# Will this change to a Trainium2 kernel pass its check?

The kernel runs 3 model parts in a row (glmedge, zamba, falcon3) on the 8 cores of one Trainium2 chip. It is written with Tile and Bass and kept as a source tree under src/, which a build step joins into one file. The check builds it, runs it in the instruction-level simulator with the race detector on, and compares the outputs with a reference. The source before the change passes.

## The change

~~~diff
--- a/src/common/ctx.py
+++ b/src/common/ctx.py
@@ -8,7 +8,7 @@
         engines = (nc.tensor, nc.scalar, nc.vector, nc.gpsimd)
         self.lanes = [Lane(tc, eng, name) for eng, name in zip(engines, ("pe", "act", "dve", "pool"))]
         self.pe, self.act, self.dve, self.pool = self.lanes
-        self.sp, self.now, self.held = nc.sync, None, set()
+        self.sp, self.now, self.held, self.qkv = nc.sync, None, set(), {}
         self.arena = Arena(nc, stack)
         self.stream = Stream(self)
         self.mm = Ring(self, self.arena.banks[0:4])
--- a/src/falcon3/hand.py
+++ b/src/falcon3/hand.py
@@ -2,7 +2,7 @@
 from src.common.types import ALU, F32, P
 from src.falcon3 import config as c
 def hand(k):
-    t, x, pay, bank = k.t, k.t("res3")[:, 0, :], k.t("pay3"), k.tr.hold(k.pe)
+    t, x, pay, bank = k.t, k.t("res30")[:], k.t("pay3"), k.tr.hold(k.pe)
     cols = bank.f32[:, 0:64].rearrange("p (j i) -> p j i", j=2)
     rows = bank.f32[0 : c.SEQ, 64:320]
     k.pe.wait(*k.now.get("res30"))
--- a/src/falcon3/out.py
+++ b/src/falcon3/out.py
@@ -10,7 +10,7 @@
     k.pe.wait(ready)
     for ch in range(c.CHUNKS):
         k.pe.matmul(y, lhsT=mix[:, ch, :], rhs=t("wo3")[:, ch, :], start=ch == 0, stop=False)
-    full = k.pe.tick(k.pe.matmul(y, lhsT=t("pick")[:], rhs=t("res3")[:, 0, :], start=False, stop=True))
+    full = k.pe.tick(k.pe.matmul(y, lhsT=t("pick")[:], rhs=t("res30")[:], start=False, stop=True))
     k.dve.wait(full)
     ready = k.dve.tick(k.dve.tensor_copy(t("y3s")[:], y))
     bank.free(ready)
--- a/src/falcon3/plan.py
+++ b/src/falcon3/plan.py
@@ -15,19 +15,19 @@
     a.place("h3g", m.G_3 + 9216, [P, 8, 80])
     a.place("y3g", m.G_3 + 10496, [c.SEQ, 8, 256])
     o = m.W_Z2
-    a.place("own3", o, [c.SEQ, 2, 512])
     for i in range(2):
-        a.place(f"turn{i}", o + 2048 + i * 2048, [c.SEQ, 4, P], F32)
-    a.place("qr", o + 6144, [c.SEQ, c.G, 2, P])
-    a.place("kr", o + 7168, [c.SEQ, 2, P])
-    a.place("p3", o + 7680, [P, 272], F32)
-    a.place("p3n", o + 8768, [P, 272])
-    a.place("mix3", o + 9312, [P, c.HD])
-    a.place("vn", o + 9824, [c.MINE, c.HD])
-    a.place("q3s", o + 10336, [c.SEQ, 512])
-    a.place("y3s", o + 11360, [c.SEQ, 256])
-    a.place("m3s", o + 11872, [P, 64])
-    a.place("m3c", o + 12000, [P, c.CHUNKS, c.SEQ])
+        a.place(f"turn{i}", o + i * 3072, [c.SEQ, 6, P], F32)
+    a.place("own3", o + 6144, [c.SEQ, 2, P])
+    a.place("qr", o + 6656, [c.SEQ, c.G, 2, P])
+    a.place("kr", o + 7680, [c.SEQ, 2, P])
+    a.place("p3", o + 8192, [P, 272], F32)
+    a.place("p3n", o + 9280, [P, 272])
+    a.place("mix3", o + 9824, [P, c.HD])
+    a.place("vn", o + 10336, [c.MINE, c.HD])
+    a.place("q3s", o + 10848, [c.SEQ, 512])
+    a.place("y3s", o + 11872, [c.SEQ, 256])
+    a.place("m3s", o + 12384, [P, 64])
+    a.place("m3c", o + 12512, [P, c.CHUNKS, c.SEQ])
     o = m.A8
     a.place("qall", o, [P, 2, c.TILES, 32])
     a.place("kTn", o + 1376, [P, 2, c.MINE])
--- a/src/falcon3/qkv.py
+++ b/src/falcon3/qkv.py
@@ -15,25 +15,22 @@
     bank.free(ready)
     k.last("q3s", ready)
 def turned(k):
-    t, own = k.t, k.t("own3")
-    ready = k.dve.tick(k.dve.tensor_copy(own[:], t("q3g")[:, bass.ds(k.dve_id // 2 * 2, 2), :]))
+    t, pair = k.t, lambda lane_id: bass.ds(lane_id // 2 * 2, 2)
+    v = k.pool.tick(k.pool.tensor_copy(t("own3")[:], t("q3g")[:, pair(k.pool_id), 384:512]))
+    src = t("q3g")[:, pair(k.dve_id), 0:384].rearrange("p g (h e) -> p g h e", h=3)
+    parts = []
+    for i, name in enumerate(("cos3", "sin3")):
+        parts.append(t(f"turn{i}")[:].rearrange("p (g h) e -> p g h e", h=3))
+        for g in range(2):
+            wide = t(name)[:].unsqueeze(1).broadcast_to([c.SEQ, 3, P])
+            ready = k.dve.tick(k.dve.tensor_tensor(parts[i][:, g], src[:, g], wide, ALU.mult))
+    (cos, sin), qr, kr = parts, t("qr"), t("kr")
     k.dve.wait(ready)
-    ready = turn(k, t("qr")[:], own[:, :, 0:256].rearrange("p g (h e) -> p g h e", h=2))
-    k.dve.wait(ready)
-    ready = turn(k, t("kr")[:].unsqueeze(1), own[:, :, 256:384].unsqueeze(1))
-    k.now.post("turned", ready)
-def turn(k, out, src):
-    g, parts = src.shape[1], []
-    for i, name in enumerate(("cos3", "sin3")):
-        part = k.t(f"turn{i}")[:, 0 : 2 * g, :].rearrange("p (g h) e -> p g h e", h=2)
-        for j in range(g):
-            wide = k.t(name)[:].unsqueeze(1).broadcast_to([c.SEQ, 2, P])
-            ready = k.dve.tick(k.dve.tensor_tensor(part[:, j], src[:, j], wide, ALU.mult))
-        parts.append(part)
-    k.dve.wait(ready)
-    cos, sin = parts
-    k.dve.tensor_tensor(out[:, :, 0, :], cos[:, :, 0, :], sin[:, :, 1, :], ALU.subtract)
-    return k.dve.tick(k.dve.tensor_tensor(out[:, :, 1, :], cos[:, :, 1, :], sin[:, :, 0, :], ALU.add))
+    k.dve.tensor_tensor(qr[:, :, 0, :], cos[:, :, 0, :], sin[:, :, 1, :], ALU.subtract)
+    k.dve.tensor_tensor(qr[:, :, 1, :], cos[:, :, 1, :], sin[:, :, 0, :], ALU.add)
+    k.dve.tensor_tensor(kr[:, 0, :], cos[:, 0, 2, :], sin[:, 1, 2, :], ALU.subtract)
+    ready = k.dve.tick(k.dve.tensor_tensor(kr[:, 1, :], cos[:, 1, 2, :], sin[:, 0, 2, :], ALU.add))
+    k.now.post("turned", ready, v)
 def columns(k):
     t, half, bank = k.t, k.t("half")[:], k.tr.hold(k.pe)
     q = bank.f32[:, 0:64].rearrange("p (e g b) -> p e g b", e=2, g=2)
@@ -44,7 +41,7 @@
         for g in range(2):
             k.pe.matmul(q[:, e, g, :], lhsT=t("qr")[:, g, e, :], rhs=half, start=True, stop=True)
         k.pe.matmul(kn[:, e, :], lhsT=t("kr")[:, e, :], rhs=half, start=True, stop=True)
-    full = k.pe.tick(k.pe.matmul(v, lhsT=half, rhs=t("own3")[:, :, 384:512], start=True, stop=True))
+    full = k.pe.tick(k.pe.matmul(v, lhsT=half, rhs=t("own3")[:], start=True, stop=True))
     k.dve.wait(full)
     k.dve.tensor_copy(t("kTn")[:], kn)
     diag = t("qbd")[:].rearrange("p e j (i s) -> p e j i s", s=c.STEP)
--- a/src/glmedge/down.py
+++ b/src/glmedge/down.py
@@ -10,12 +10,12 @@
 def leave(k, b):
     total, ready = partial.total_dve(k, k.t(f"recv{b}"))
     k.last(f"recv{b}", ready)
-    x2 = k.t("res2")[:, b, :]
+    x2 = k.t(f"res2{b}")[:]
     k.dve.wait(ready)
-    ready = k.dve.tick(k.dve.tensor_tensor(x2, total, k.t("res1")[:, b, :], ALU.add))
+    ready = k.dve.tick(k.dve.tensor_tensor(x2, total, k.t(f"res1{b}")[:], ALU.add))
     k.now.post("tree read", ready)
     k.now.post(f"res2{b}", ready)
 def pack(k, b):
-    x2 = k.t("res2")[:, b, :]
+    x2 = k.t(f"res2{b}")[:]
     payload.fill(k, f"pay{b}", x2, x2, k.t("gains")[:, 18:20], *k.now.get(f"res2{b}"))
 
--- a/src/glmedge/plan.py
+++ b/src/glmedge/plan.py
@@ -36,8 +36,9 @@
         a.place(f"probn{i}", at + 3072, [P, 2, 384])
         a.place(f"probT{i}", at + 4608, [P, 2, 3, P])
     a.place("x_sl", m.A7, [P, 3, c.SLICE])
-    a.place("res1", m.A7 + 1536, [P, 3, c.SLICE], F32)
-    a.place("res2", m.A7 + 4608, [P, 3, c.SLICE])
+    for b in range(c.BLOCKS):
+        a.place(f"res1{b}", m.A7 + 1536 + b * 1024, [P, c.SLICE], F32)
+        a.place(f"res2{b}", m.A7 + 4608 + b * 512, [P, c.SLICE])
     s = m.A8 + 3168
     for i, name in enumerate([f"r{n}{b}" for n in range(1, 5) for b in range(3)] + ["soft0", "soft1", "ss4", "r5", "soft3"]):
         a.place(name, s + 32 * i, [P, 8], F32)
--- a/src/glmedge/project.py
+++ b/src/glmedge/project.py
@@ -7,12 +7,12 @@
         mm = k.pe.matmul(bank.f32[:, 0 : c.SLICE], lhsT=mix[:, ch // 2, ch % 2, :], rhs=t("wo1")[:, ch, :], start=ch == 0, stop=ch == c.CHUNKS - 1)
     full = k.pe.tick(mm)
     k.dve.wait(full)
-    x1 = t("res1")[:, b, :]
+    x1 = t(f"res1{b}")[:]
     ready = k.dve.tick(k.dve.tensor_tensor(x1, bank.f32[:, 0 : c.SLICE], t("x_sl")[:, b, :], ALU.add))
     bank.free(ready)
     k.pool.wait(ready, *k.now.get(f"xb{b % 2} read"))
     k.now.post(f"xb{b}", k.pool.tick(k.pool.tensor_copy(t(f"xb{b % 2}")[:], x1)))
 def pack(k, b):
-    read = payload.fill(k, f"pay{b}", k.t("res1")[:, b, :], k.t(f"xb{b % 2}")[:], k.t("gains")[:, 16:18], *k.now.get(f"xb{b}"))
+    read = payload.fill(k, f"pay{b}", k.t(f"res1{b}")[:], k.t(f"xb{b % 2}")[:], k.t("gains")[:, 16:18], *k.now.get(f"xb{b}"))
     k.now.post(f"xb{b % 2} read", read)
 
--- a/src/glmedge/qkv.py
+++ b/src/glmedge/qkv.py
@@ -1,15 +1,18 @@
 from src.common.types import ACTF, ALU, P
 from src.glmedge import config as c
-def products(k, b):
-    t, hT = k.t, k.t(f"hT{b}")
-    bank = k.mm.hold(k.pe)
-    for ch in range(c.CHUNKS):
-        if ch % 8 == 0:
-            k.pe.wait(*k.now.get(f"hT{b} half{ch // 8}"))
-        mm = k.pe.matmul(bank.f32, lhsT=hT[:, ch, :], rhs=t(f"wqkv{ch // 8}")[:, ch % 8, :], start=ch == 0, stop=ch == c.CHUNKS - 1)
+def products(k, b, h):
+    hT, w = k.t(f"hT{b}"), k.t(f"wqkv{h}")
+    if h == 0:
+        k.qkv[b] = k.mm.hold(k.pe)
+    k.pe.wait(*k.now.get(f"hT{b} half{h}"))
+    for ch in range(8):
+        mm = k.pe.matmul(k.qkv[b].f32, lhsT=hT[:, 8 * h + ch, :], rhs=w[:, ch, :], start=h == ch == 0, stop=h == 1 and ch == 7)
     full = k.pe.tick(mm)
-    k.last("wqkv0", full)
-    k.last("wqkv1", full)
+    k.last(f"wqkv{h}", full)
+    if h:
+        split(k, b, k.qkv[b], full)
+def split(k, b, bank, full):
+    t = k.t
     r = t(f"r1{b}")[:, 0:1]
     heads, qkb = bank.f32[:, 0:384].rearrange("p (h e) -> p h e", h=3), t(f"qkb{b % 2}")
     k.act.wait(full, *k.now.get(f"r1{b}"), *k.now.get("rot0 read"))
--- a/src/schedule.py
+++ b/src/schedule.py
@@ -33,7 +33,7 @@
     k.sp_id, k.pool_id, k.dve_id = k.sp.partition_id(), k.pool.partition_id(), k.dve.partition_id()
     issue = k.stream.issue
     issue("constants", load.constants(k), k.act)
-    issue("loads1", [*load.block(k, 0), *load.attention(k, 0), *load.attention(k, 1), *load.block(k, 1), *load.block(k, 2)])
+    issue("loads1", [*load.block(k, 0), *load.attention(k, 0), *load.block(k, 1), *load.block(k, 2), *load.attention(k, 1)])
     issue("loads2", [*load.out(k), *load.residual(k), *load.ffn(k, 0), *load.ffn(k, 1)])
     consts.build(k)
     qkv.double(k)
@@ -48,12 +48,13 @@
         for b in BLOCKS:
             do(enter.columns, b)
             do(enter.stats, b)
-        do(qkv.products, 0)
-        do(qkv.products, 1)
+            do(qkv.products, b, 0)
+        do(qkv.products, 0, 1)
+        do(qkv.products, 1, 1)
         do(qkv.columns, 0)
         do(attend.scores, 0)
         do(attend.weigh, 0)
-        do(qkv.products, 2)
+        do(qkv.products, 2, 1)
         do(qkv.columns, 1)
         do(attend.turn, 0)
         do(attend.scores, 1)
@@ -68,14 +69,13 @@
         do(attend.mix, 2)
     for b in BLOCKS:
         x.gather(t(f"mixg{b}")[:].rearrange("p r h t -> p r (h t)"), t(f"mixs{b}")[:].rearrange("p h t -> p (h t)"))
-    with section(k, "project") as do:
-        do(project.product, 0)
-        do(project.product, 1)
-        do(project.pack, 0)
-        do(project.product, 2)
-        do(project.pack, 1)
-        do(project.pack, 2)
-    for b in BLOCKS:
+    for b in BLOCKS:
+        with section(k, f"project{b}") as do:
+            if b == 0:
+                do(project.product, 0)
+            if b < 2:
+                do(project.product, b + 1)
+            do(project.pack, b)
         x.gather(t(f"x1g{b}")[:], t(f"pay{b}")[:])
     issue("loads3", [k.stream.hold("x1g1"), *load.down(k), *load2.constants(k), *load2.first(k), *load2.gate(k)])
     issue("loads4", [*load3.keys(k, 0), *load3.keys(k, 1)])
@@ -98,18 +98,18 @@
     for b in (0, 1):
         x.scatter(t(f"recv{b}")[:, :, 0:256], t(f"part{b % 2}")[:, :, 0:256])
     with section(k, "ffn2") as do:
+        do(ffn.half, 2, 1)
         do(down.leave, 0)
-        do(ffn.half, 2, 1)
         do(down.pack, 0)
         do(ffn.turn, 2, 1)
+        do(down.product, 2)
         do(down.leave, 1)
         do(down.pack, 1)
-        do(down.product, 2)
+    x.gather(t("x1g0")[:], t("pay0")[:])
+    x.scatter(t("recv2")[:, :, 0:256], t("part0")[:, :, 0:256])
+    x.gather(t("x1g1")[:], t("pay1")[:])
     for b in (0, 1):
-        x.gather(t(f"x1g{b}")[:], t(f"pay{b}")[:])
-    x.scatter(t("recv2")[:, :, 0:256], t("part0")[:, :, 0:256])
-    for b in (0, 1):
-        x.rows(0, b, t("res2")[:, b, :])
+        x.rows(0, b, t(f"res2{b}")[:])
     setup.start(k)
     setup3.constants(k)
     issue("loads5", [*load2.out(k), *load3.constants(k), *load3.products(k), *load3.out(k)])
@@ -149,75 +149,77 @@
         do(taps.columns, 1)
         do(steps.rows, 1)
         do(steps.values, 1)
-        do(inproj.values, 2)
         do(gate.out, 0)
     x.scatter(t("recv0")[:], t("part0")[:])
-    x.rows(0, 2, t("res2")[:, 2, :])
-    with section(k, "ssm1") as do:
+    x.rows(0, 2, t("res22")[:])
+    with section(k, "hand") as do:
+        do(inproj.values, 2)
         do(steps.widths, 2)
         do(scan.fades, 1, 0)
         do(scan.links, 1, 0)
         do(taps.weigh, 2)
+        do(gate.leave, 0)
+        do(hand.hand)
+    x.gather(t("h3g")[:], t("pay3")[:])
+    x.rows(1, 0, t("res30")[:])
+    with section(k, "products3") as do:
         do(inproj.gate, 2)
         do(steps.sums, 2)
         do(taps.shift, 2)
+        do(keys.keys, 0)
+        do(qkv3.products)
+    x.gather(t("q3g")[:], t("q3s")[:])
+    issue("loads6", [*load3.keys(k, 2), *load3.values(k)])
+    setup3.zeros(k)
+    with section(k, "ssm1") as do:
         do(scan.mix, 1, 0)
         do(scan.fades, 1, 1)
         do(scan.links, 1, 1)
-        do(keys.keys, 0)
         do(taps.columns, 2)
         do(steps.rows, 2)
+        do(keys.keys, 1)
         do(scan.mix, 1, 1)
         do(gate.combine, 1)
-        do(gate.leave, 0)
-        do(keys.keys, 1)
-        do(hand.hand)
-    x.gather(t("h3g")[:], t("pay3")[:])
-    x.rows(1, 0, t("res3")[:, 0, :])
-    issue("loads6", [*load3.keys(k, 2), *load3.keys(k, 3), *load3.values(k)])
-    with section(k, "ssm2") as do:
+        do(scan.fades, 2, 0)
+        do(scan.links, 2, 0)
         do(gate.turn, 1)
         do(steps.values, 2)
-        do(scan.fades, 2, 0)
-        do(scan.links, 2, 0)
         do(gate.out, 1)
     x.scatter(t("recv1")[:], t("part1")[:])
-    setup3.zeros(k)
+    issue("loads7", load3.keys(k, 3))
     for b in BLOCKS:
         x.store(0, b)
     with section(k, "scan2") as do:
         do(scan.mix, 2, 0)
         do(scan.fades, 2, 1)
         do(scan.links, 2, 1)
+        do(qkv3.turned)
         do(keys.keys, 2)
         do(scan.mix, 2, 1)
         do(scan.fades, 2, 2)
         do(scan.links, 2, 2)
-        do(qkv3.products)
+        do(qkv3.columns)
+        do(keys.keys, 3)
         do(scan.mix, 2, 2)
         do(gate.combine, 2)
-    x.gather(t("q3g")[:], t("q3s")[:])
-    with section(k, "last") as do:
-        do(keys.keys, 3)
+        do(attend3.scores)
         do(gate.turn, 2)
-        do(gate.leave, 1)
-        do(gate.out, 2)
-    x.scatter(t("recv2")[:], t("part0")[:])
-    x.rows(1, 1, t("res3")[:, 1, :])
-    for b in (0, 1):
-        x.store(1, b)
-    with section(k, "attention3") as do:
-        do(qkv3.turned)
-        do(qkv3.columns)
-        do(attend3.scores)
         do(attend3.turn)
         do(attend3.mix)
     x.gather(t("m3g")[:], t("m3s")[:])
-    with section(k, "out") as do:
+    with section(k, "out2") as do:
+        do(gate.out, 2)
+        do(gate.leave, 1)
+    x.scatter(t("recv2")[:], t("part0")[:])
+    x.rows(1, 1, t("res31")[:])
+    with section(k, "out3") as do:
+        do(out3.out)
+    x.gather(t("y3g")[:], t("y3s")[:])
+    for b in (0, 1):
+        x.store(1, b)
+    k.sp.dma_start(out=k.outs[2].rearrange("i (r f) -> i r f", r=8), in_=t("y3g")[:])
+    with section(k, "end") as do:
         do(gate.leave, 2)
-        do(out3.out)
-    x.rows(1, 2, t("res3")[:, 2, :])
-    x.gather(t("y3g")[:], t("y3s")[:])
+    x.rows(1, 2, t("res32")[:])
     x.store(1, 2)
-    k.sp.dma_start(out=k.outs[2].rearrange("i (r f) -> i r f", r=8), in_=t("y3g")[:])
 
--- a/src/zamba/gate.py
+++ b/src/zamba/gate.py
@@ -36,7 +36,7 @@
     bank, full = partial.total_pe(k, recv)
     k.last(f"recv{b}", full, factor)
     k.dve.wait(full, factor)
-    ready = k.dve.tick(k.dve.scalar_tensor_tensor(t("res3")[:, b, :], bank.f32[:, 0:256], r, t("res2")[:, b, :], ALU.mult, ALU.add))
+    ready = k.dve.tick(k.dve.scalar_tensor_tensor(t(f"res3{b}")[:], bank.f32[:, 0:256], r, t(f"res2{b}")[:], ALU.mult, ALU.add))
     bank.free(ready)
     k.now.post(f"res3{b}", ready)
 
--- a/src/zamba/plan.py
+++ b/src/zamba/plan.py
@@ -29,8 +29,9 @@
     a.place("vskip", m.A6 + 5632, [P, c.VAL], F32)
     a.place("mT", m.A7, [P, c.OCH, P])
     a.place("step", m.A7 + 1024, [P, 16, 8], F32)
-    a.place("res3", m.A7 + 1536, [P, 3, 256])
     a.place("dsp", m.A9 + 1024, [P, 3, 24])
     a.place("rsp", m.A9 + 1184, [P, 72])
     a.place("pg", m.A7 + 3072, [P, P])
+    for b in range(c.BLOCKS):
+        a.place(f"res3{b}", m.A7 + 1536 + b * 512, [P, 256])
 
~~~

## Review

The diff splits residual tiles, reorders sections and moves collectives. Which files exist under src, so that the memory map, the collectives and the section machinery can be found?

~~~text
$ wc -l src/*
    1 src/NAME
  206 src/build.py
   40 src/common/arena.py
   39 src/common/consts.py
   23 src/common/ctx.py
   21 src/common/exchange.py
   48 src/common/lanes.py
    2 src/common/loads.py
   15 src/common/norms.py
   31 src/common/partial.py
   19 src/common/payload.py
   15 src/common/plan.py
   27 src/common/stream.py
    8 src/common/types.py
   77 src/falcon3/attend.py
    7 src/falcon3/config.py
   17 src/falcon3/hand.py
   18 src/falcon3/keys.py
   15 src/falcon3/load.py
   17 src/falcon3/out.py
   40 src/falcon3/plan.py
   59 src/falcon3/qkv.py
   16 src/falcon3/setup.py
   59 src/glmedge/attend.py
    9 src/glmedge/config.py
   20 src/glmedge/down.py
   21 src/glmedge/enter.py
   40 src/glmedge/ffn.py
   29 src/glmedge/load.py
   53 src/glmedge/plan.py
   17 src/glmedge/project.py
   52 src/glmedge/qkv.py
   34 src/main.py
  222 src/schedule.py
    9 src/zamba/config.py
   41 src/zamba/gate.py
   39 src/zamba/inproj.py
   22 src/zamba/load.py
   35 src/zamba/plan.py
   47 src/zamba/scan.py
   10 src/zamba/setup.py
   60 src/zamba/steps.py
   40 src/zamba/taps.py
 1620 total
~~~

The listing showed src/common/arena.py with 40 lines. How does the arena place a tile, and does it guard bytes that two placed tiles share, or leave that to the plan?

~~~text
$ cat -n src/common/arena.py | sed -n '1,40p'
1	from concourse import mybir
2	from src.common.types import BF, F32, P
3	KB = 1024
4	BASE, SIZE = 16512, 212_800
5	class Arena:
6	    def __init__(self, nc, stack):
7	        self.nc, self.tensors, self.spans = nc, {}, {}
8	        left = nc._sbuf_addr_for_side("left")
9	        stack.enter_context(nc.sbuf_tensor("arena", [P, BASE - left + SIZE], mybir.dt.uint8))
10	        self.banks = [nc.alloc_psum_tensor(f"bank{i}", [P, 512], F32) for i in range(8)]
11	    def place(self, name, offset, shape, dtype=BF):
12	        size = 4 if dtype == F32 else 2
13	        for n in shape[1:]:
14	            size *= n
15	        assert offset % 32 == 0 and offset + size <= SIZE, (name, offset, size)
16	        assert name not in self.tensors, name
17	        self.spans[name] = (offset, offset + size)
18	        self.tensors[name] = self.nc.alloc_sbuf_tensor_at(name, list(shape), dtype, offset=BASE + offset)
19	        return self.tensors[name]
20	    def __getitem__(self, name):
21	        return self.tensors[name]
22	class Bank:
23	    def __init__(self, k, name, handle):
24	        self.k, self.name = k, name
25	        self.f32, self.bf = handle[:], handle[:].bitcast(BF)
26	    def free(self, *marks):
27	        self.k.last(self.name, *marks)
28	        self.k.held.discard(self.name)
29	class Ring:
30	    def __init__(self, k, banks):
31	        self.k, self.banks, self.turn = k, banks, 0
32	    def hold(self, lane):
33	        handle = self.banks[self.turn % len(self.banks)]
34	        self.turn += 1
35	        name = handle.name
36	        assert name not in self.k.held, f"{name} is still in use"
37	        self.k.held.add(name)
38	        self.k.now.used[name] = handle[:]
39	        lane.wait(*self.k.now.ends.get(name, ()))
40	        return Bank(self.k, name, handle)
~~~

The listing showed src/common/exchange.py with 21 lines. Which semaphores, queues and waits do gather, scatter, rows and store use?

~~~text
$ cat -n src/common/exchange.py | sed -n '1,21p'
1	from src.common.types import GROUP, RAW
2	class Exchange:
3	    def __init__(self, k, buffers, rounds):
4	        self.k, self.turn = k, 0
5	        self.cc = k.stack.enter_context(k.tc.collective(replica_groups=GROUP, shared_outs=buffers, sems=rounds))
6	    def send(self, out, src, **pattern):
7	        out, src = out.bitcast(RAW), src.bitcast(RAW)
8	        sem = self.cc.sems[self.turn]
9	        self.turn += 1
10	        inc = self.cc.remote_dma_broadcast_einops(out, src, remote_sem=sem, **pattern)
11	        self.cc.wait_inc(sem, inc, acquire=[out])
12	    def gather(self, out, mine):
13	        self.send(out, mine, repeat="R p f -> S p R f")
14	    def scatter(self, out, parts):
15	        self.send(out, parts, rearrange="R p S f -> S p R f")
16	    def rows(self, layer, b, mine):
17	        self.gather(self.k.y[layer][b], mine)
18	    def store(self, layer, b):
19	        out = self.k.outs[layer][b * 128 : (b + 1) * 128, :]
20	        rows = self.k.y[layer][b].rearrange("p r f -> r p f")
21	        self.k.sp.dma_start(out=out.rearrange("p (r f) -> r p f", r=8), in_=rows)
~~~

The listing showed src/common/lanes.py with 48 lines. How do a lane's tick and wait work, and how are the posted values kept?

~~~text
$ cat -n src/common/lanes.py | sed -n '1,48p'
1	from contextlib import contextmanager
2	class Lane:
3	    def __init__(self, tc, eng, name):
4	        self.eng, self.sem = eng, tc.alloc_semaphore(name)
5	        self.start()
6	    def __getattr__(self, name):
7	        return getattr(self.eng, name)
8	    def start(self):
9	        self.count, self.seen = 0, {}
10	    def tick(self, inst):
11	        inst.then_inc(self.sem, 1)
12	        self.count += 1
13	        return self, self.count
14	    def wait(self, *marks):
15	        for lane, count in filter(None, marks):
16	            if self.seen.get(id(lane), 0) < count:
17	                self.eng.wait_ge(lane.sem, count)
18	                self.seen[id(lane)] = count
19	class Section:
20	    def __init__(self, k):
21	        self.k, self.used, self.ends, self.spans, self.marks = k, {}, {}, {}, {}
22	        self.stage = set()
23	    def post(self, name, *marks):
24	        self.marks[name] = marks
25	    def get(self, name):
26	        return self.marks.get(name, ())
27	    def do(self, stage, *args):
28	        before, self.stage = [lane.count for lane in self.k.lanes], set()
29	        stage(self.k, *args)
30	        for name in self.stage:
31	            span = self.spans.setdefault(name, {})
32	            span.update((i, lane.count) for i, lane in enumerate(self.k.lanes) if lane.count > before[i])
33	    def ends_of(self, name):
34	        return self.ends.get(name) or [(self.k.lanes[i], count) for i, count in self.spans[name].items()]
35	@contextmanager
36	def section(k, name):
37	    for lane in k.lanes:
38	        lane.start()
39	    done, k.now = {}, Section(k)
40	    with k.tc.tile_critical(name=name, done=done):
41	        yield k.now.do
42	        for lane in k.lanes:
43	            if lane.count:
44	                done[lane.sem, lane.count] = []
45	        for tensor, whole in k.now.used.items():
46	            for lane, count in k.now.ends_of(tensor):
47	                done.setdefault((lane.sem, count), []).append(whole)
48	    k.now = None
~~~

arena.py lines 11-19 show placement at a raw offset with bounds and name checks, and no overlap check there. exchange.py lines 6-21 show every send taking the next semaphore, and lanes.py lines 23-34 and 36-47 show that marks live in one section and that its releases come from last marks or stage counts. The diff splits res3 in A7 and leaves other zamba tiles in place. Which zamba tiles share the bytes of W_Z2 with the falcon3 tiles?

~~~text
$ cat -n src/zamba/plan.py | sed -n '1,35p'
1	from src.common import plan as m
2	from src.common.types import F32, P
3	from src.zamba import config as c
4	def place(a):
5	    a.place("wv2", m.W_U1, [P, c.CHUNKS, c.VAL])
6	    a.place("ws2", m.W_U2, [P, c.CHUNKS, 136])
7	    a.place("wz2", m.W_Z2, [P, c.CHUNKS, c.VAL])
8	    for n in range(4):
9	        a.place(f"wo2{n}", m.W_O2 + n * 4096, [P, c.OCH, 512])
10	    o = m.CONST + 3328
11	    a.place("taps", o, [P, c.TAPS, c.WIDE])
12	    a.place("rows", o + 5120, [P, 3, 8])
13	    a.place("dtb", o + 5184, [P, 8], F32)
14	    a.place("decay", o + 5216, [P, 8], F32)
15	    a.place("skip", o + 5248, [P, 8], F32)
16	    a.place("m", o + 5376, [P, c.VAL], F32)
17	    a.place("mb", o + 7424, [P, c.VAL])
18	    a.place("link", o + 8448, [P, P])
19	    for i in range(2):
20	        a.place(f"tapped{i}", m.A3 + i * 5120, [P, c.TAPS, c.WIDE])
21	        a.place(f"fade{i}", m.A5 + i * 2048, [P, 8, P])
22	        a.place(f"mask{i}", m.A5 + 4096 + i * 2048, [P, 8, P])
23	        a.place(f"u{i}", m.A6 + i * 1280, [P, c.WIDE])
24	        a.place(f"sz{i}", m.A6 + 3584 + i * 1024, [P, c.VAL])
25	    a.place("pgT", m.A3 + 10240, [64, 2, 3, P])
26	    a.place("runT", m.A3 + 11776, [72, 3, P])
27	    a.place("vdt", m.A5 + 8192, [P, 3, 8, 64])
28	    a.place("val", m.A6 + 2560, [P, c.VAL])
29	    a.place("vskip", m.A6 + 5632, [P, c.VAL], F32)
30	    a.place("mT", m.A7, [P, c.OCH, P])
31	    a.place("step", m.A7 + 1024, [P, 16, 8], F32)
32	    a.place("res3", m.A7 + 1536, [P, 3, 256])
33	    a.place("dsp", m.A9 + 1024, [P, 3, 24])
34	    a.place("rsp", m.A9 + 1184, [P, 72])
35	    a.place("pg", m.A7 + 3072, [P, P])
~~~

The diff and the plan give four hazards: q3s in W_Z2 over wz2 in one section, PSUM banks held over more stages, marks lost between split sections, and rings rewritten in one section. The old order puts qkv3.products and inproj.gate 2 in different sections, and the change joins them. In falcon3/qkv.py, which engine writes q3s, and after which waits?

~~~text
$ cat -n src/falcon3/qkv.py | sed -n '1,59p'
1	from concourse import bass
2	from src.common import norms
3	from src.common.types import ACTF, ALU, P
4	from src.falcon3 import config as c
5	def products(k):
6	    t, x, bank = k.t, k.t("h3g"), k.mm.hold(k.pe)
7	    r = t("r5")[0 : c.SEQ, 0:1]
8	    factor = norms.gathered(k, r, x[0 : c.SEQ, :, 64:66], c.D, c.EPS)
9	    for ch in range(c.CHUNKS):
10	        j = ch % 2 * c.SEQ
11	        mm = k.pe.matmul(bank.f32[0 : c.SEQ, :], lhsT=x[:, ch // 2, j : j + c.SEQ], rhs=t("w3")[:, ch, :], start=ch == 0, stop=ch == c.CHUNKS - 1)
12	    full = k.pe.tick(mm)
13	    k.act.wait(full, factor)
14	    ready = k.act.tick(k.act.activation(t("q3s")[:], bank.f32[0 : c.SEQ, :], ACTF.Copy, scale=r))
15	    bank.free(ready)
16	    k.last("q3s", ready)
17	def turned(k):
18	    t, own = k.t, k.t("own3")
19	    ready = k.dve.tick(k.dve.tensor_copy(own[:], t("q3g")[:, bass.ds(k.dve_id // 2 * 2, 2), :]))
20	    k.dve.wait(ready)
21	    ready = turn(k, t("qr")[:], own[:, :, 0:256].rearrange("p g (h e) -> p g h e", h=2))
22	    k.dve.wait(ready)
23	    ready = turn(k, t("kr")[:].unsqueeze(1), own[:, :, 256:384].unsqueeze(1))
24	    k.now.post("turned", ready)
25	def turn(k, out, src):
26	    g, parts = src.shape[1], []
27	    for i, name in enumerate(("cos3", "sin3")):
28	        part = k.t(f"turn{i}")[:, 0 : 2 * g, :].rearrange("p (g h) e -> p g h e", h=2)
29	        for j in range(g):
30	            wide = k.t(name)[:].unsqueeze(1).broadcast_to([c.SEQ, 2, P])
31	            ready = k.dve.tick(k.dve.tensor_tensor(part[:, j], src[:, j], wide, ALU.mult))
32	        parts.append(part)
33	    k.dve.wait(ready)
34	    cos, sin = parts
35	    k.dve.tensor_tensor(out[:, :, 0, :], cos[:, :, 0, :], sin[:, :, 1, :], ALU.subtract)
36	    return k.dve.tick(k.dve.tensor_tensor(out[:, :, 1, :], cos[:, :, 1, :], sin[:, :, 0, :], ALU.add))
37	def columns(k):
38	    t, half, bank = k.t, k.t("half")[:], k.tr.hold(k.pe)
39	    q = bank.f32[:, 0:64].rearrange("p (e g b) -> p e g b", e=2, g=2)
40	    kn = bank.f32[:, 64:96].rearrange("p (e b) -> p e b", e=2)
41	    v = bank.f32[0 : c.MINE, 96:352]
42	    k.pe.wait(*k.now.get("turned"))
43	    for e in range(2):
44	        for g in range(2):
45	            k.pe.matmul(q[:, e, g, :], lhsT=t("qr")[:, g, e, :], rhs=half, start=True, stop=True)
46	        k.pe.matmul(kn[:, e, :], lhsT=t("kr")[:, e, :], rhs=half, start=True, stop=True)
47	    full = k.pe.tick(k.pe.matmul(v, lhsT=half, rhs=t("own3")[:, :, 384:512], start=True, stop=True))
48	    k.dve.wait(full)
49	    k.dve.tensor_copy(t("kTn")[:], kn)
50	    diag = t("qbd")[:].rearrange("p e j (i s) -> p e j i s", s=c.STEP)
51	    for e in range(2):
52	        src = q[:, e].rearrange("p g (j i) -> p j i g", i=c.EACH)
53	        k.dve.tensor_copy(diag[:, e, :, :, 0:2], src)
54	        ready = k.dve.tick(k.dve.tensor_copy(t("qall")[:, e, :, 0:8].rearrange("p j (i g) -> p j i g", g=2), src))
55	    k.act.wait(ready)
56	    vn = k.act.tick(k.act.copy(t("vn")[:], v))
57	    bank.free(vn)
58	    k.now.post("columns", ready)
59	    k.now.post("vn", vn)
~~~

The change joins scan.fades 2,0 and scan.mix 1,1 into one section, which the old order kept apart. Which ring slots do fades, links and mix use in scan.py, and which marks do they wait for?

~~~text
$ cat -n src/zamba/scan.py | sed -n '1,47p'
1	from src.common.types import ACTF, ALU, P
2	def ring(b, r):
3	    return (b * (b + 1) // 2 + r) % 2
4	def fades(k, b, r):
5	    t, now, runT, i = k.t, k.now, k.t("runT"), ring(b, r)
6	    fade = t(f"fade{i}")
7	    k.pe.wait(*now.get(f"runT{b}"))
8	    for q in range(2):
9	        bank = k.sm.hold(k.pe)
10	        heads = bank.f32.rearrange("p (h t) -> p h t", h=4)
11	        for h in range(4):
12	            pick = lambda name: t(name)[:, 4 * q + h : 4 * q + h + 1].broadcast_to([72, P])
13	            k.pe.matmul(heads[:, h, :], lhsT=pick("sel"), rhs=runT[:, b, :], start=h == 0, stop=False)
14	            mm = k.pe.matmul(heads[:, h, :], lhsT=runT[:, r, :], rhs=pick("nsel"), start=False, stop=r < b and h == 3)
15	        if r == b:
16	            later = t("fbias")[:].unsqueeze(1).broadcast_to([P, 4, P])
17	            mm = k.pe.matmul(heads, lhsT=t("ident")[:], rhs=later, start=False, stop=True)
18	        full = k.pe.tick(mm)
19	        k.act.wait(full, *now.get(f"fade{i} read"))
20	        ready = k.act.tick(k.act.activation(fade[:, 4 * q : 4 * q + 4, :], heads, ACTF.Exp))
21	        bank.free(ready)
22	    now.post(f"fade{i}", ready)
23	def links(k, b, r):
24	    t, now, i, bank = k.t, k.now, ring(b, r), k.tr.hold(k.pe)
25	    k.pe.wait(*now.get(f"pgT{b}"))
26	    full = k.pe.tick(k.pe.matmul(bank.f32[:, 0:P], lhsT=t("pgT")[:, 0, r, :], rhs=t("pgT")[:, 1, b, :], start=True, stop=True))
27	    k.act.wait(full, *now.get("link read"))
28	    ready = k.act.tick(k.act.copy(t("link")[:], bank.f32[:, 0:P]))
29	    bank.free(ready)
30	    k.dve.wait(ready, *now.get(f"fade{i}"), *now.get(f"mask{i} read"))
31	    both = t("link")[:].unsqueeze(1).broadcast_to([P, 8, P])
32	    ready = k.dve.tick(k.dve.tensor_tensor(t(f"mask{i}")[:], t(f"fade{i}")[:], both, ALU.mult))
33	    now.post("link read", ready)
34	    now.post(f"fade{i} read", ready)
35	    now.post(f"mask{i}", ready)
36	def mix(k, b, r):
37	    t, now, i = k.t, k.now, ring(b, r)
38	    mask = t(f"mask{i}")
39	    if r == 0:
40	        now.acc = k.mm.hold(k.pe)
41	    k.pe.wait(*now.get(f"mask{i}"), *now.get(f"vdt{r}"))
42	    for h in range(8):
43	        out = now.acc.f32[:, h * 64 : (h + 1) * 64]
44	        mm = k.pe.matmul(out, lhsT=mask[:, h, :], rhs=t("vdt")[:, r, h, :], start=r == h == 0, stop=r == b and h == 7)
45	    full = k.pe.tick(mm)
46	    now.post(f"mask{i} read", full)
47	    now.post("acc", full)
~~~

The change moves inproj.values 2 behind the scatter and inproj.gate 2 behind hand. Which tiles do the stages of inproj.py read and write, and which waits do they carry?

~~~text
$ cat -n src/zamba/inproj.py | sed -n '1,39p'
1	from src.common import norms
2	from src.common.types import ACTF, ALU, P
3	from src.zamba import config as c
4	def stats(k, b):
5	    r = k.t(f"r3{b}")[:, 0:1]
6	    k.now.post(f"r3{b}", norms.gathered(k, r, k.t(f"x1g{b}")[:, :, 256:258], c.D, c.EPS))
7	def product(k, b, name, n):
8	    x, w, bank = k.t(f"x1g{b}"), k.t(name), k.mm.hold(k.pe)
9	    for ch in range(c.CHUNKS):
10	        j = ch % 2 * P
11	        mm = k.pe.matmul(bank.f32[:, 0:n], lhsT=x[:, ch // 2, j : j + P], rhs=w[:, ch, :], start=ch == 0, stop=ch == c.CHUNKS - 1)
12	    full = k.pe.tick(mm)
13	    k.last(name, full)
14	    k.last(f"x1g{b}", full, *k.now.get(f"r3{b}"))
15	    return bank, full
16	def narrow(k, b):
17	    t, now, r = k.t, k.now, k.t(f"r3{b}")[:, 0:1]
18	    bank, full = product(k, b, "ws2", 136)
19	    k.dve.wait(full, *now.get(f"r3{b}"), *now.get("step read"))
20	    ready = k.dve.tick(k.dve.scalar_tensor_tensor(t("step")[:, 0, :], bank.f32[:, 128:136], r, t("dtb")[:], ALU.mult, ALU.add))
21	    now.post("step", ready)
22	    k.act.wait(ready, *now.get(f"u{b % 2} read"))
23	    ready = k.act.tick(k.act.activation(t(f"u{b % 2}")[:, c.VAL : c.WIDE], bank.f32[:, 0:128], ACTF.Copy, scale=r))
24	    bank.free(ready)
25	    now.post(f"u{b % 2} narrow", ready)
26	def values(k, b):
27	    bank, full = product(k, b, "wv2", c.VAL)
28	    k.act.wait(full, *k.now.get(f"r3{b}"), *k.now.get(f"u{b % 2} read"))
29	    r = k.t(f"r3{b}")[:, 0:1]
30	    ready = k.act.tick(k.act.activation(k.t(f"u{b % 2}")[:, 0 : c.VAL], bank.f32, ACTF.Copy, scale=r))
31	    bank.free(ready)
32	    k.now.post(f"u{b % 2} wide", ready)
33	def gate(k, b):
34	    bank, full = product(k, b, "wz2", c.VAL)
35	    k.act.wait(full, *k.now.get(f"r3{b}"), *k.now.get(f"sz{b % 2} read"))
36	    r = k.t(f"r3{b}")[:, 0:1]
37	    ready = k.act.tick(k.act.activation(k.t(f"sz{b % 2}")[:], bank.f32, ACTF.Silu, scale=r))
38	    bank.free(ready)
39	    k.now.post(f"sz{b % 2}", ready)
~~~

Answers: act writes q3s after a PE tick (qkv.py lines 12-14) later than the wz2 products; scan.py line 3 puts (1,0) and (2,0) in slot 1, guarded by marks. Which ring does each stage hold?

~~~text
$ grep -rnE '\.hold\(|now\.acc|k\.qkv\b' src
src/schedule.py:80:    issue("loads3", [k.stream.hold("x1g1"), *load.down(k), *load2.constants(k), *load2.first(k), *load2.gate(k)])
src/common/partial.py:5:        bank = k.mm.hold(k.pe)
src/common/partial.py:28:    bank = k.mm.hold(k.pe)
src/common/consts.py:34:    bank = k.tr.hold(k.pe)
src/common/payload.py:4:    n, bank = out.shape[1], k.tr.hold(k.pe)
src/zamba/inproj.py:8:    x, w, bank = k.t(f"x1g{b}"), k.t(name), k.mm.hold(k.pe)
src/zamba/gate.py:7:    summed = k.dve.tick(k.dve.tensor_tensor(m, now.acc.f32, t("vskip")[:], ALU.add))
src/zamba/gate.py:8:    now.acc.free(summed)
src/zamba/steps.py:30:    t, now, bank = k.t, k.now, k.tr.hold(k.pe)
src/zamba/steps.py:41:    now, bank = k.now, k.tr.hold(k.pe)
src/zamba/taps.py:20:        bank = k.mm.hold(k.pe)
src/zamba/taps.py:31:    bank = k.tr.hold(k.pe)
src/zamba/scan.py:9:        bank = k.sm.hold(k.pe)
src/zamba/scan.py:24:    t, now, i, bank = k.t, k.now, ring(b, r), k.tr.hold(k.pe)
src/zamba/scan.py:40:        now.acc = k.mm.hold(k.pe)
src/zamba/scan.py:43:        out = now.acc.f32[:, h * 64 : (h + 1) * 64]
src/glmedge/project.py:5:    t, mix, bank = k.t, k.t(f"mixg{b}"), k.mm.hold(k.pe)
src/glmedge/enter.py:11:        bank = k.tr.hold(k.pe)
src/glmedge/ffn.py:22:    x, w, bank = k.t(f"x1g{b}"), k.t(name), k.mm.hold(k.pe)
src/glmedge/ffn.py:30:    now, bank, hid = k.now, k.tr.hold(k.pe), k.t(f"hid{b % 2}")
src/glmedge/attend.py:7:    banks = [k.mm.hold(k.pe), k.mm.hold(k.pe)] if b == 2 else [k.sm.hold(k.pe)] * 2
src/glmedge/attend.py:35:    bank, i = k.tr.hold(k.pe), b % 2
src/glmedge/attend.py:48:    t, bank, i = k.t, k.mm.hold(k.pe), b % 2
src/glmedge/qkv.py:5:    bank = k.mm.hold(k.pe)
src/glmedge/qkv.py:40:    bank, qkb = k.tr.hold(k.pe), k.t(f"qkb{b % 2}")
src/falcon3/hand.py:5:    t, x, pay, bank = k.t, k.t("res3")[:, 0, :], k.t("pay3"), k.tr.hold(k.pe)
src/falcon3/attend.py:15:    t, bank = k.t, k.mm.hold(k.pe)
src/falcon3/attend.py:41:    t, bank = k.t, k.tr.hold(k.pe)
src/falcon3/attend.py:55:    t, bank = k.t, k.mm.hold(k.pe)
src/falcon3/attend.py:66:    bank = k.tr.hold(k.pe)
src/falcon3/qkv.py:6:    t, x, bank = k.t, k.t("h3g"), k.mm.hold(k.pe)
src/falcon3/qkv.py:38:    t, half, bank = k.t, k.t("half")[:], k.tr.hold(k.pe)
src/falcon3/out.py:4:    t, bank = k.t, k.mm.hold(k.pe)
src/falcon3/keys.py:5:        bank = k.tr.hold(k.pe)
~~~

The hold list shows keys.py on the tr ring (line 5). Which docs lines define tile_critical?

~~~text
$ grep -rnE 'tile_critical|wait_inc' docs
(library or docs, not printed)
~~~

The grep pointed to 02-tile.md lines 118-140. What does a section with done wait for, and how does it treat overlapping tiles?

~~~text
$ cat -n docs/trainium-docs/programming-models/02-tile.md | sed -n '112,175p'
(library or docs, not printed)
~~~

For a section with done=, 02-tile.md lines 153-154 put an access in the body behind earlier work on the same tensor, and at the section's edges also on an alias that alloc_sbuf_tensor_at placed under another name; lines 118 and 169 leave the order inside the body to the kernel. Open are load.py, ffn.py, hand.py, glmedge/attend.py and the register slice in turned. Does the changed kernel pass?

## Verdict

1. The change splits res1, res2 and res3 by block, cuts project into three sections, overlaps layers 2 and 3, and reorders collectives.
2. Memory: res1, res2 and res3 keep their old spans (1536+3*1024=4608, 4608+3*512=6144 and 1536+3*512=3072 in A7). In W_Z2 each turn tile takes 6*128*4=3072 bytes and the following offsets abut.
3. q3s now shares a section with wz2. PE finishes the wz2 products before its tick in qkv.py line 12, and act waits for that tick on line 13 before it writes. This hazard is closed.
4. Lost marks: xb, link, fade and mask cross section edges. lanes.py lines 26-47 list their final counts, and by 02-tile.md lines 153-154 code behind the section that depends on what the body did with a listed tile waits for that tile's value, at the section's edges also through an alias that alloc_sbuf_tensor_at placed under another name. This hazard is closed.
5. Slot 1 in ssm1: scan.py lines 30 and 46 make the links of (2,0) wait for the mask read of (1,0). This hazard is closed.
6. Banks: enter uses tr, attention holds three mm banks once its first loop is over, and the fourth goes to attend.mix. In scan2 the accumulator is freed before scores, and keys use tr. This hazard is closed.
7. Collectives: each send takes its own semaphore in one order. q3g needs h3g from each core, and recv1 needs x1g1. No cycle found.
8. turned: PE waits for both the DVE and pool marks. The register slice followed by rearrange is the weightiest open risk, likely accepted; load.py, ffn.py, hand.py and glmedge/attend.py were not read.

Forecast: passes.

## The check

~~~text
tile_stack_glmedge_zamba_falcon3.py: 41 modules, 1460 lines
Relative error of output 0 in the simulator: 4.263e-03
Relative error of output 1 in the simulator: 6.463e-03
Relative error of output 2 in the simulator: 7.217e-03
1 passed
~~~

## What the pass rests on

The check passed with errors 4.263e-03, 6.463e-03 and 7.217e-03 for outputs 0, 1 and 2, so the register slice was accepted. The candidate for what the pass rests on is mark v in turned. Which stages of scan2 use the pool lane, and so could order PE after it otherwise?

~~~text
$ grep -rnE 'k\.pool\.|own3|"turned"' src
src/schedule.py:33:    k.sp_id, k.pool_id, k.dve_id = k.sp.partition_id(), k.pool.partition_id(), k.dve.partition_id()
src/schedule.py:41:        k.pool.memset(t(f"pay{b}")[:], 0.0)
src/common/consts.py:4:    k.pool.memset(out, start)
src/common/consts.py:5:    k.pool.affine_select(out, out, [[step, out.shape[-1]]], op, fill, base=base, channel_multiplier=per_partition)
src/common/consts.py:19:    k.pool.memset(t("ones")[:], 1.0)
src/common/consts.py:26:    k.pool.memset(t("mhalf")[:], -0.5)
src/common/consts.py:27:    k.pool.memset(t("sel3")[:], 1.0)
src/common/consts.py:28:    k.pool.affine_select(t("sel3")[:], t("sel3")[:], [[-32, 3], [-1, 8]], ALU.is_equal, 0.0, base=0, channel_multiplier=1)
src/common/consts.py:30:    k.pool.tensor_tensor(m[:, 0, :], m[:, 0, :], m[:, 1, :], ALU.add)
src/common/consts.py:31:    k.pool.tensor_tensor(t("sel")[:], m[:, 0, :], m[:, 2, :], ALU.add)
src/common/consts.py:32:    k.pool.tensor_scalar(t("nsel")[:], t("sel")[:], -1.0, None, ALU.mult)
src/common/norms.py:11:    k.pool.wait(mean)
src/common/norms.py:12:    return k.pool.tick(k.pool.tensor_tensor(out, out, k.t("mhalf")[0 : out.shape[0], 0 : out.shape[1]], ALU.pow))
src/zamba/setup.py:8:    k.pool.memset(t("rsp")[:], 0.0)
src/zamba/setup.py:10:        k.pool.memset(t(f"part{i}")[:, :, 256:272], 0.0)
src/zamba/gate.py:13:    k.pool.wait(gated, *now.get("mb read"))
src/zamba/gate.py:14:    half = k.pool.tick(k.pool.tensor_copy(t("mb")[:], m))
src/zamba/steps.py:57:    k.pool.wait(*now.get("val"), *now.get("vskip read"))
src/zamba/steps.py:58:    skip = k.pool.tick(k.pool.tensor_tensor(t("vskip")[:].rearrange("p (h e) -> p h e", h=8), v, wide(t("skip")[:]), ALU.mult))
src/glmedge/project.py:13:    k.pool.wait(ready, *k.now.get(f"xb{b % 2} read"))
src/glmedge/project.py:14:    k.now.post(f"xb{b}", k.pool.tick(k.pool.tensor_copy(t(f"xb{b % 2}")[:], x1)))
src/glmedge/qkv.py:55:        k.pool.tensor_copy(k.t("cos2")[:].rearrange("p b (i two) -> p b i two", two=2)[:, :, :, i], k.t("cos1")[:])
src/falcon3/setup.py:16:        k.pool.memset(k.t(name)[:], 0.0)
src/falcon3/plan.py:20:    a.place("own3", o + 6144, [c.SEQ, 2, P])
src/falcon3/qkv.py:19:    v = k.pool.tick(k.pool.tensor_copy(t("own3")[:], t("q3g")[:, pair(k.pool_id), 384:512]))
src/falcon3/qkv.py:33:    k.now.post("turned", ready, v)
src/falcon3/qkv.py:39:    k.pe.wait(*k.now.get("turned"))
src/falcon3/qkv.py:44:    full = k.pe.tick(k.pe.matmul(v, lhsT=half, rhs=t("own3")[:], start=True, stop=True))
~~~

The grep shows own3 written by pool in falcon3/qkv.py line 19, read by PE in line 44, and pool used in scan2 again through gate.combine, which comes after columns. Does the check fail once turned posts the DVE mark alone?

Mark v in falcon3/qkv.py line 33 makes PE wait (line 39) for the pool copy into own3 (line 19) before the matmul of line 44 reads own3. The old code copied own3 on DVE, where the one DVE mark covered it. By 02-tile.md line 118 Tile adds no waits between the instructions of a section's body, here that of scan2, and the DVE mark does not follow from pool. Without v, the pool write and the PE read of own3 are unordered and should be reported as a data race.

~~~diff
--- a/src/falcon3/qkv.py
+++ b/src/falcon3/qkv.py
@@ -30,7 +30,7 @@
     k.dve.tensor_tensor(qr[:, :, 1, :], cos[:, :, 1, :], sin[:, :, 0, :], ALU.add)
     k.dve.tensor_tensor(kr[:, 0, :], cos[:, 0, 2, :], sin[:, 1, 2, :], ALU.subtract)
     ready = k.dve.tick(k.dve.tensor_tensor(kr[:, 1, :], cos[:, 1, 2, :], sin[:, 0, 2, :], ALU.add))
-    k.now.post("turned", ready, v)
+    k.now.post("turned", ready)
 def columns(k):
     t, half, bank = k.t, k.t("half")[:], k.tr.hold(k.pe)
     q = bank.f32[:, 0:64].rearrange("p (e g b) -> p e g b", e=2, g=2)
~~~

Data race: the race detector should raise RaceCondition on own3 between the GpSimd copy of qkv.py line 19 and the PE matmul of line 44.

~~~text
tile_stack_glmedge_zamba_falcon3.py: 41 modules, 1460 lines
E   concourse.bass_interp.WorkerRaceCondition: Worker process crashed during simulation: 2 (exit code 1), 6 (exit code 1), 7 (exit code 1), 8 (exit code 1)
E   Worker 2 raised bass_rust.RaceCondition: Single-core race (core 1)
E   READ(timed_kernel/own3_249) without proper synchronization with prior op WRITE(timed_kernel/own3_249) which is Pool instruction #73, but this READ is only synchronized with Pool instructions through #72.
E   Prior Instruction I-2317 :  PL TensorCopy wait:S[DMAHOSTGEN3_88]>=80 out=[dt.bfloat16@timed_kernel/own3_249_set:[[256, 32], [1, 256]]] in=[dt.bfloat16@timed_kernel/q3g_243_set:R[Pool_tmp_3636][[4096, 32], [512, 2], [1, 128]]]  update:S[pool]++1 layer=timed_kernel
E   Current Instruction I-2393 :  PE Matmult out=[dt.float32@bank5_set+96:[[512, 16], [1, 256]]] in=[dt.bfloat16@timed_kernel/own3_249_set:[[256, 32], [1, 256]], dt.bfloat16@timed_kernel/half_265_set:[[16, 32], [1, 16]]] start_tensor_calc=True stop_tensor_calc=True tile_size=(32, 32) tile_position=(0, 0)  update:S[pe]++1 layer=timed_kernel
E   Prior WRITE AP: PhysicalAccessPattern(ap=[[256, 32], [1, 256]], offset=0, dtype=dt.bfloat16, dynamic_ap_info=None, memref='timed_kernel/own3_249', memsetref='timed_kernel/own3_249_set', shape_register=None, bass_ap=None)
E   Current READ AP: PhysicalAccessPattern(ap=[[256, 32], [1, 256]], offset=0, dtype=dt.bfloat16, dynamic_ap_info=None, memref='timed_kernel/own3_249', memsetref='timed_kernel/own3_249_set', shape_register=None, bass_ap=None)
E   Shadow view of prior WRITE:1187
E   Shadow view of current READ:1187
E   Prior Instruction Traceback:
E     File "test_sim_stack_glmedge_zamba_falcon3.py", line 1161, in test_tile_stack_glmedge_zamba_falcon3
E       _rtest()
E     File "test_sim_stack_glmedge_zamba_falcon3.py", line 867, in test_tile_stack_glmedge_zamba_falcon3
E       _ret = tile_stack_glmedge_zamba_falcon3_kernel(tc, ins, outs)
E     File "src/main.py:34, in tile_stack_glmedge_zamba_falcon3_kernel
E       schedule__run(common_ctx__Ctx(tc, ins, outs, stack))
E     File "src/schedule.py:24, in schedule__run
E       schedule__layer2(k)
E     File "src/schedule.py:196, in schedule__layer2
E       do(falcon3_qkv__turned)
E     File "src/common/lanes.py:29, in do
E       stage(self.k, *args)
E     File "src/falcon3/qkv.py:19, in falcon3_qkv__turned
E       v = k.pool.tick(k.pool.tensor_copy(t("own3")[:], t("q3g")[:, pair(k.pool_id), 384:512]))
E   Current Instruction Traceback:
E     File "test_sim_stack_glmedge_zamba_falcon3.py", line 1161, in test_tile_stack_glmedge_zamba_falcon3
E       _rtest()
E     File "test_sim_stack_glmedge_zamba_falcon3.py", line 867, in test_tile_stack_glmedge_zamba_falcon3
E       _ret = tile_stack_glmedge_zamba_falcon3_kernel(tc, ins, outs)
E     File "src/main.py:34, in tile_stack_glmedge_zamba_falcon3_kernel
E       schedule__run(common_ctx__Ctx(tc, ins, outs, stack))
E     File "src/schedule.py:24, in schedule__run
E       schedule__layer2(k)
E     File "src/schedule.py:201, in schedule__layer2
E       do(falcon3_qkv__columns)
E     File "src/common/lanes.py:29, in do
E       stage(self.k, *args)
E     File "src/falcon3/qkv.py:44, in falcon3_qkv__columns
E       full = k.pe.tick(k.pe.matmul(v, lhsT=half, rhs=t("own3")[:], start=True, stop=True))
E   caused by RuntimeError: in instruction I-2393: OpDebugInfo(OpDebugInfoData { op_name: None, tensorizer_id: None, filename: Some("tile_stack_glmedge_zamba_falcon3.py"), lineno: Some(493), bass_funcname: Some("falcon3_qkv__columns"), kernel_name: Some("test_tile_stack_glmedge_zamba_falcon3:timed_kernel"), 
E   (The other workers' errors are in this exception's `raised`, and on stderr.)
1 failed
~~~

## Why

The changed kernel passed with all three outputs compared. In src/falcon3/qkv.py, turned now copies the v columns of q3g into own3 on Pool, and DVE computes qr and kr. The "turned" mark carries both the DVE tick and the Pool tick v, and columns makes PE wait for that mark before its matmul reads own3. With v removed, worker 2 raised RaceCondition: the PE read of own3 was only synchronized with Pool instructions through #72, and the write was #73. That run isolates this wait; the runs do not isolate the split residual tiles, the moved sections or the new order of sends. In these versions, the PE read of own3 held where the posted marks covered the tick of the copy into own3, and raced where they did not.

Read before the verdict: src/common/arena.py:1-40, src/common/exchange.py:1-21, src/common/lanes.py:1-48, src/zamba/plan.py:1-35, src/falcon3/qkv.py:1-59, src/zamba/scan.py:1-47, src/zamba/inproj.py:1-39, docs/trainium-docs/programming-models/02-tile.md:112-175.
